# Will this change to a Trainium2 kernel pass its check?

The kernel runs 3 model parts in a row (fnetl, yuan, dsdec) on the 8 cores of one Trainium2 chip. It is written with Tile and Bass and kept as a source tree under src/, which a build step joins into one file. The check builds it, runs it in the instruction-level simulator with the race detector on, and compares the outputs with a reference. The source before the change passes.

## The change

~~~diff
--- a/src/common/constants.py
+++ b/src/common/constants.py
@@ -1,5 +1,6 @@
 import numpy as np
 from concourse import bass, mybir
+from src.common import warm
 from src.common.stream import Load
 COPY = mybir.ActivationFunctionType.Copy
 IDENT, TURN_Y, CAUSAL, TURN_D, BLOCKS, WIDTH = 0, 128, 256, 376, 440, 444
@@ -42,6 +43,7 @@
 def identities(kit):
     nc, dve, pool, a = kit.nc, kit.dve, kit.pool, kit.arena
     dve.hold(nc.gpsimd, dve.tick(nc.vector.memset(a["ONES_B"][:], 1.0)))
+    dve.hold(nc.tensor, warm.start(kit))
     nc.vector.memset(a["EPS"][:], 1e-6)
     for out in (a["CB"][:, :128], a["IDF"][:]):
         ins = nc.gpsimd.affine_select(out, a["ONES_B"][:], [[-1, 128]], mybir.AluOpType.is_equal, 0.0, channel_multiplier=1)
--- a/src/common/plan.py
+++ b/src/common/plan.py
@@ -24,6 +24,7 @@
 PLACES = {
     "CB": ("K", 0, (128, 444), bf),
     "ONES_B": ("K", 1280, (128, 128), bf),
+    "ZEROS": ("K", 4960, (128, 256), bf),
     "IDF": ("K", 1536, (128, 128), f32),
     "VECB": ("K", 2048, (128, 108), bf),
     "YGA": ("K", 2272, (128, 16), f32),
@@ -84,7 +85,7 @@
     "WO": ("B", 24576, (128, 2, 2048), bf),
     "WDN": ("C", 0, (128, 6, 2048), bf),
     "ZR": ("W12", 0, (128, 8, 40), bf),
-    "LNZ": ("K", 4960, (128, 80), f32),
+    "LNZ": ("K", 5472, (128, 80), f32),
     "RATEZ": ("W9", 0, (128, 8, 40), f32),
     "CRS": ("W1", 0, (128, 2, 320), f32),
     "GZ": ("C", 2560, (128, 8, 320), bf),
--- /dev/null
+++ b/src/common/warm.py
@@ -0,0 +1,8 @@
+def start(kit):
+    return kit.dve.tick(kit.nc.vector.memset(kit.arena["ZEROS"][:], 0.0))
+def fill(kit, bank, count):
+    a, out = kit.arena, kit.arena.bank(bank, 256)
+    for _ in range(count):
+        ins = kit.nc.tensor.matmul(out, a["ONES_B"][:], a["ZEROS"][:], start=True, stop=True)
+    return kit.pe.tick(ins)
+
--- a/src/dsdec/stage_out.py
+++ b/src/dsdec/stage_out.py
@@ -4,6 +4,7 @@
 def run(kit):
     nc, a, pe, act, dve = kit.nc, kit.arena, kit.pe, kit.act, kit.dve
     with kit.section("dsdec_out") as s:
+        kit.stream.feed(until="WD3:0", after=(kit.pool, kit.pool.tick(nc.gpsimd.nop())))
         turned = a.bank(2, 2 * KC * B, dtype=mybir.dt.bfloat16).rearrange("p (h k t) -> p h k t", h=2, k=KC)
         for head in range(2):
             for k in range(KC):
--- a/src/fnetl/dft.py
+++ b/src/fnetl/dft.py
@@ -1,5 +1,5 @@
 from concourse import mybir
-from src.common import constants
+from src.common import constants, warm
 from src.common.layout import cols
 from src.fnetl.config import KD, KP, KT, ROWS
 CT_BANKS = ((0, range(3)), (1, range(3, KT)))
@@ -26,6 +26,7 @@
 def partial_sums(kit, s, identity):
     nc, a, pe, act, dve, hold = kit.nc, kit.arena, kit.pe, kit.act, kit.dve, kit.stream.hold
     pt = a["PT"]
+    warm.fill(kit, P_BANKS[0], 18)
     kit.pool.hold(nc.tensor, identity)
     turned = turned_rows(kit)
     for i in range(KT):
--- a/src/fnetl/stage_ffn.py
+++ b/src/fnetl/stage_ffn.py
@@ -1,5 +1,5 @@
 from concourse import mybir
-from src.common import constants, evacuate, norm
+from src.common import constants, evacuate, norm, warm
 from src.common.constants import vec
 from src.common.layout import cols
 from src.fnetl.config import EVEN, HALF, KD, KF, ODD, ROWS, part_of
@@ -100,14 +100,16 @@
         pair = (m, m + 1)
         kit.pe.tick(down_products(kit, EVEN, pair, [kit.arena.bank(EVEN_BANKS[n], ALL) for n in pair])[-1])
 def even_down(kit):
-    a, pe, act, dve = kit.arena, kit.pe, kit.act, kit.dve
+    nc, a, pe, act, dve = kit.nc, kit.arena, kit.pe, kit.act, kit.dve
     with kit.section("fnetl_even_down") as s:
         down(kit, s, EVEN, EVEN_BANKS, made=AHEAD)
+        act.hold(nc.tensor, 1)
+        warm.fill(kit, EVEN_BANKS[0], 5)
         kit.stream.feed(until="LAT2", after=(pe, 1))
         s.ends_all(pe, act, dve)
         FoldHalves(kit, ("WQ", range(FIRST_FOLDS, KD))).steps(KD)
         s.last()
-        s.ends(pe, *a.get("H1", "WD1"))
+        s.ends(pe, *a.get("H1", "WD1", "ZEROS", "ONES_B"))
         s.ends(act, *a.get("WQ", "FOLD", "YGA"))
         s.ends(dve, *a.get("YGA", "WQ", "FOLD"))
 
--- a/src/fnetl/stage_rows.py
+++ b/src/fnetl/stage_rows.py
@@ -17,9 +17,9 @@
         dft.partial_sums(kit, s, constants.identities(kit))
         s.last()
         s.ends(kit.pool, *a.get("CB", "IDF", "ONES_B"))
-        s.ends(kit.pe, *a.get("CB", "CT", "CTT", "X", "XH", "IMW", "CD", "SD", "PT"))
+        s.ends(kit.pe, *a.get("ZEROS", "ONES_B", "CB", "CT", "CTT", "X", "XH", "IMW", "CD", "SD", "PT"))
         s.ends(kit.act, *a.get("CTT", "PT"))
-        s.ends(kit.dve, *a.get("CB", "ONES_B", "EPS", "MASKS", "IMW", "CTT", "PT"))
+        s.ends(kit.dve, *a.get("CB", "ONES_B", "ZEROS", "EPS", "MASKS", "IMW", "CTT", "PT"))
         s.ends_all(kit.pe, kit.act, kit.dve)
 def run(kit):
     nc, a, pe, act, dve, pool = kit.nc, kit.arena, kit.pe, kit.act, kit.dve, kit.pool
--- a/src/yuan/attend.py
+++ b/src/yuan/attend.py
@@ -79,6 +79,7 @@
     nc, a, pe, act, dve = kit.nc, kit.arena, kit.pe, kit.act, kit.dve
     p, heads = Projection(kit), [Head(kit, 0), Head(kit, 1)]
     folds = FoldHalves(kit, ("WV", range(KZ)))
+    p.blocks(s)
     for j in range(4):
         p.raw(j)
     s.ends(pe, *a.get("GZ", "WK", "WQ"))
@@ -98,12 +99,12 @@
     p.turn(2)
     folds.steps(2)
     p.turn_leaves(2, act)
-    p.blocks(s)
     act.hold(nc.tensor, p.turned[1][1])
     dve.hold(nc.tensor, p.products[2])
     heads[0].score()
     p.turn(3)
-    dve.hold(nc.tensor, p.by_block)
+    kit.pool.hold(nc.tensor, p.by_block)
+    dve.hold(nc.tensor, folds.added[-1])
     act.hold(nc.tensor, p.rates_out)
     p.values(0)
     heads[0].maxima()
--- a/src/yuan/project.py
+++ b/src/yuan/project.py
@@ -15,8 +15,8 @@
     def blocks(self, s):
         kit, a = self.kit, self.kit.arena
         by_block = a["GZC"][:].rearrange("p k (r t) -> p k r t", r=8)
-        self.by_block = kit.dve.tick(kit.nc.vector.tensor_copy(by_block, self.z.rearrange("p r k t -> p k r t")))
-        s.ends(kit.dve, *a.get("GZ", "GZC"))
+        self.by_block = kit.pool.tick(kit.nc.gpsimd.tensor_copy(by_block, self.z.rearrange("p r k t -> p k r t")))
+        s.ends(kit.pool, *a.get("GZ", "GZC"))
     def raw(self, j):
         name, head = ORDER[j]
         out = self.kit.arena.bank(RAW[j], T)
--- a/src/yuan/stage_finish.py
+++ b/src/yuan/stage_finish.py
@@ -18,13 +18,13 @@
         for part in range(2):
             bank = a.bank(BANKS[part], 320).rearrange("p (m t) -> p m t", m=KZ)
             n = dve.tick(nc.vector.tensor_tensor(y[:, :, :, part], bank, a["X2"][:, KZ * part : KZ * part + KZ, :], ADD))
+        kit.stream.feed(until="WD3:5", after=(dve, n), window=2)
         dve.hold(nc.tensor, n)
         rows = a.bank(2, 1024, rows=2 * ROWS, dtype=mybir.dt.bfloat16)
         for j in range(KZ):
             both = y[:, j].rearrange("p t h -> p (t h)")
             ins = nc.tensor.transpose(rows[:, 128 * j : 128 * j + 128], both, a["CB"][:, :128])
         pe.hold(nc.scalar, pe.tick(ins))
-        kit.stream.feed(until="WD3:5", after=(pe, pe.n), window=2)
         act.tick(nc.scalar.copy(a["Y1R"][:], rows))
         s.ends(act, a["Y1R"])
         s.last()
~~~

## Review

The change adds a ZEROS tile, warm-up matmuls, moved stream feeds and a Pool copy. What offsets does src/common/plan.py give the tiles of region K, and how large is that region?

~~~text
$ cat -n src/common/plan.py | sed -n '1,80p'
1	from concourse import mybir
2	bf, f32 = mybir.dt.bfloat16, mybir.dt.float32
3	REGIONS = {
4	    "K": 7552,
5	    "A": 44032,
6	    "B": 32768,
7	    "C": 24576,
8	    "D": 16384,
9	    "F": 27648,
10	    "H": 12288,
11	    "OUT": 10240,
12	    "IN": 10240,
13	    "W1": 2560,
14	    "W2": 6144,
15	    "W6": 4864,
16	    "W7": 1280,
17	    "W8": 1280,
18	    "W9": 1664,
19	    "W11": 4096,
20	    "W12": 768,
21	    "W13": 1920,
22	    "W14": 2304,
23	}
24	PLACES = {
25	    "CB": ("K", 0, (128, 444), bf),
26	    "ONES_B": ("K", 1280, (128, 128), bf),
27	    "IDF": ("K", 1536, (128, 128), f32),
28	    "VECB": ("K", 2048, (128, 108), bf),
29	    "YGA": ("K", 2272, (128, 16), f32),
30	    "EPS": ("K", 2336, (128, 1), f32),
31	    "TURN3": ("K", 2368, (128, 2), bf),
32	    "COS2": ("K", 2400, (128, 320), bf),
33	    "SIN2": ("K", 3040, (128, 320), bf),
34	    "M3": ("K", 3680, (128, 128), bf),
35	    "STAT": ("K", 4064, (128, 64), f32),
36	    "LNR": ("K", 4320, (128, 160), f32),
37	    "GCR": ("K", 4960, (3, 512), bf),
38	    "QP": ("K", 5984, (128, 5, 3, 32), bf),
39	    "IMW": ("K", 6944, (128, 2, 128), bf),
40	    "MASKS": ("K", 7488, (128, 3), f32),
41	    "X": ("A", 0, (128, 5, 512), bf),
42	    "CD": ("A", 5120, (128, 4, 1024), bf),
43	    "SD": ("A", 13312, (128, 4, 1024), bf),
44	    "CT": ("A", 21504, (80, 2, 2, 640), bf),
45	    "X1R": ("C", 0, (128, 2, 8, 40), f32),
46	    "CTT": ("A", 26624, (128, 5, 320), bf),
47	    "PT": ("A", 29824, (128, 4, 2, 160), bf),
48	    "XH": ("A", 32384, (80, 2, 512), bf),
49	    "PS": ("A", 34432, (128, 2, 8, 80), bf),
50	    "PX": ("W8", 0, (128, 8, 80), bf),
51	    "TABF": ("C", 8768, (128, 316), f32),
52	    "VECR": ("C", 10816, (128, 128), bf),
53	    "CSN": ("C", 11584, (80, 2, 4, 64), bf),
54	    "Y0R": ("W11", 2048, (128, 1024), bf),
55	    "H1": ("C", 12800, (128, 4, 640), bf),
56	    "WU1": ("D", 0, (128, 8, 512), bf),
57	    "WD1": ("D", 8192, (128, 4, 1024), bf),
58	    "FOLD": ("H", 0, (128, 4, 256), bf),
59	    "VS": ("W1", 0, (128, 8, 80), f32),
60	    "CV": ("W2", 0, (128, 8, 80), f32),
61	    "SQ": ("W2", 2560, (128, 8, 80), bf),
62	    "X1B0": ("W2", 3840, (128, 8, 40), bf),
63	    "X1B1": ("W2", 4480, (128, 8, 40), bf),
64	    "VB": ("W7", 0, (128, 8, 80), bf),
65	    "Y0T": ("W8", 0, (128, 8, 80), bf),
66	    "SUME": ("C", 17920, (128, 8, 320), bf),
67	    "CVE": ("C", 7680, (128, 8, 40), f32),
68	    "SQE": ("C", 8960, (128, 8, 40), bf),
69	    "VBE": ("C", 9600, (128, 8, 40), bf),
70	    "VSE": ("C", 10240, (128, 8, 40), f32),
71	    "SUM0": ("H", 2048, (128, 8, 320), bf),
72	    "SUM1": ("H", 7168, (128, 8, 320), bf),
73	    "OUT0": ("OUT", 0, (128, 8, 320), bf),
74	    "OUT1": ("OUT", 5120, (128, 8, 320), bf),
75	    "IN0": ("IN", 0, (128, 8, 320), bf),
76	    "IN1": ("IN", 5120, (128, 8, 320), bf),
77	    "GATE0": ("A", 0, (128, 8, 688), bf),
78	    "UP0": ("A", 11008, (128, 8, 688), bf),
79	    "GATE1": ("A", 22016, (128, 8, 688), bf),
80	    "UP1": ("A", 33024, (128, 8, 688), bf),
~~~

In region K of 7552 bytes GCR covers 4960 to 5984, so ZEROS at 4960 to 5472 and LNZ moved to 5472 to 5792 both lie over GCR, without touching each other or QP at 5984. Which files make up src/, so that the stream and section code can be opened?

~~~text
$ wc -l src/*
     1 src/NAME
   206 src/build.py
    33 src/common/arena.py
    67 src/common/constants.py
    27 src/common/evacuate.py
    81 src/common/exchange.py
    15 src/common/fold.py
    20 src/common/kit.py
    14 src/common/layout.py
    13 src/common/lines.py
    53 src/common/norm.py
   169 src/common/plan.py
    33 src/common/section.py
    60 src/common/stream.py
    24 src/dsdec/config.py
    29 src/dsdec/loads.py
    42 src/dsdec/new_token.py
   124 src/dsdec/stage_attend.py
    56 src/dsdec/stage_cache.py
    82 src/dsdec/stage_ffn.py
    31 src/dsdec/stage_finish.py
    34 src/dsdec/stage_out.py
   109 src/dsdec/stage_queries.py
    23 src/fnetl/config.py
    84 src/fnetl/dft.py
    17 src/fnetl/loads.py
   112 src/fnetl/stage_ffn.py
    59 src/fnetl/stage_norm.py
    40 src/fnetl/stage_rows.py
     5 src/main.py
   112 src/schedule.py
   143 src/yuan/attend.py
    20 src/yuan/config.py
    23 src/yuan/enter.py
    19 src/yuan/loads.py
    36 src/yuan/prepare.py
    79 src/yuan/project.py
    23 src/yuan/stage_attention.py
    92 src/yuan/stage_ffn.py
    33 src/yuan/stage_finish.py
    36 src/yuan/stage_norm.py
  2279 total
~~~

The file src/common/stream.py is named by the import in constants.py. What does feed do with until, after and window, and on which engine are its loads issued?

~~~text
$ cat -n src/common/stream.py | sed -n '1,80p'
1	from collections import namedtuple
2	RING = 7
3	Load = namedtuple("Load", "key target dst src")
4	Ticket = namedtuple("Ticket", "section sem value")
5	def kilobytes(load):
6	    return load.dst.free_nbytes() / 1024
7	class Stream:
8	    def __init__(self, tc):
9	        self.nc = tc.nc
10	        self.sems = [tc.alloc_semaphore(f"stream_{i}") for i in range(RING)]
11	        self.counts = [0] * RING
12	        self.turn = 0
13	        self.section = None
14	        self.group = []
15	        self.pending, self.tickets = [], {}
16	        self.sides = [tc.alloc_semaphore(f"stream_side{i}") for i in range(2)]
17	    def enter(self, section):
18	        self.section, self.counts = section, [0] * RING
19	    def plan(self, *lists):
20	        for loads in lists:
21	            self.pending += loads
22	    def feed(self, size=None, *, until=None, after=None, window=None):
23	        if after:
24	            after[0].hold(self.nc.sync, after[1])
25	        if until:
26	            size = sum(map(kilobytes, self.pending[: 1 + max(i for i, x in enumerate(self.pending) if x.key == until)]))
27	        while self.pending and size >= kilobytes(self.pending[0]) - 0.01:
28	            load = self.pending.pop(0)
29	            size -= kilobytes(load)
30	            self.start(load, window)
31	    def aside(self, engine, loads, lane):
32	        for load in loads:
33	            engine.dma_start(load.dst, load.src).then_inc(self.sides[lane], 16)
34	        for load in loads:
35	            self.section.at(self.sides[lane], 16 * len(loads), (load.target,))
36	            self.tickets[load.key] = [Ticket(self.section, self.sides[lane], 16 * len(loads))]
37	    def start(self, load, window=None):
38	        engine = self.nc.sync
39	        if self.group and self.group[-1].key != load.key:
40	            self.close()
41	        i = self.turn % RING
42	        for before in (RING, window):
43	            j = (self.turn - before) % RING if before else i
44	            if before and not self.group and self.counts[j]:
45	                engine.wait_ge(self.sems[j], self.counts[j])
46	        engine.dma_start(load.dst, load.src).then_inc(self.sems[i], 16)
47	        self.counts[i] += 16
48	        self.group.append(load)
49	    def close(self):
50	        if self.group:
51	            i = self.turn % RING
52	            self.section.at(self.sems[i], self.counts[i], {id(load.target): load.target for load in self.group}.values())
53	            self.tickets.setdefault(self.group[0].key, []).append(Ticket(self.section, self.sems[i], self.counts[i]))
54	            self.group = []
55	            self.turn += 1
56	    def hold(self, engine, *keys):
57	        self.close()
58	        for ticket in (t for key in keys for t in self.tickets[key]):
59	            if ticket.section is self.section:
60	                engine.wait_ge(ticket.sem, ticket.value)
~~~

stream.py shows feed holding nc.sync on a tick, then issuing loads on nc.sync over a ring of 7 semaphores, and entries of the section record each load's end. What does a section do on entry and exit with ends, ends_all, at and last?

~~~text
$ cat -n src/common/section.py | sed -n '1,33p'
1	class Section:
2	    def __init__(self, kit, name):
3	        self.kit, self.done = kit, {}
4	        self.guard = kit.tc.tile_critical(name=name, done=self.done)
5	    def __enter__(self):
6	        for line in self.kit.lines:
7	            line.n = 0
8	        self.kit.arena.touched.clear()
9	        self.kit.arena.used.clear()
10	        self.kit.stream.enter(self)
11	        self.guard.__enter__()
12	        return self
13	    def ends(self, line, *tensors):
14	        self.at(line.sem, line.n, tensors)
15	    def ends_all(self, *lines):
16	        for line in lines:
17	            self.ends(line, *(self.kit.arena.banks[i] for i in sorted(self.kit.arena.touched)))
18	    def at(self, sem, value, tensors):
19	        self.done.setdefault((sem, value), []).extend(t[:] for t in tensors)
20	    def last(self):
21	        for line in self.kit.lines:
22	            if line.n:
23	                line.chain()
24	                line.tick(line.engine.nop())
25	                self.at(line.sem, line.n, ())
26	    def __exit__(self, *exc):
27	        self.kit.stream.close()
28	        listed = {t.name for tensors in self.done.values() for t in tensors}
29	        missing = {name for name in self.kit.arena.used if self.kit.arena.placed[name].name not in listed}
30	        assert exc[0] or not missing, f"done= leaves out {sorted(missing)}: the section would drain"
31	        for line in self.kit.lines:
32	            assert exc[0] or not line.n or (line.sem, line.n) in self.done, "last() is missing"
33	        return self.guard.__exit__(*exc)
~~~

Section entry clears line counts and exit requires each used tile in done. In yuan/attend.py, which GZ and GZC readers and writers, and which pool and dve ticks, surround the moved p.blocks line?

~~~text
$ cat -n src/yuan/attend.py | sed -n '68,143p'
68	        kit.pe.hold(engine, full)
69	        for j, (first, rows) in enumerate(TT):
70	            ins = copy(a["PTT"][:rows, self.head, j, : T - first], flat[:rows, STARTS[j] : STARTS[j] + T - first])
71	        return line.tick(ins)
72	    def mix(self):
73	        a, out = self.kit.arena, self.kit.arena.bank(MIXED[self.head], T)
74	        for j, (first, rows) in enumerate(TT):
75	            v = a["V"][:rows, j, 128 * self.head : 128 * self.head + 128]
76	            ins = self.kit.nc.tensor.matmul(out[:, first:], v, a["PTT"][:rows, self.head, j, : T - first], start=j == 0, stop=j == 2)
77	        return self.kit.pe.tick(ins)
78	def run(kit, s, output):
79	    nc, a, pe, act, dve = kit.nc, kit.arena, kit.pe, kit.act, kit.dve
80	    p, heads = Projection(kit), [Head(kit, 0), Head(kit, 1)]
81	    folds = FoldHalves(kit, ("WV", range(KZ)))
82	    for j in range(4):
83	        p.raw(j)
84	    s.ends(pe, *a.get("GZ", "WK", "WQ"))
85	    p.scale_tables()
86	    p.product(0)
87	    p.product(1)
88	    folds.steps(2)
89	    p.product(2)
90	    folds.steps(2)
91	    p.product(3)
92	    folds.steps(2)
93	    p.turn(0)
94	    p.turn(1)
95	    p.turn_leaves(0, act)
96	    p.turn_leaves(1, act)
97	    p.rates(4)
98	    p.turn(2)
99	    folds.steps(2)
100	    p.turn_leaves(2, act)
101	    p.blocks(s)
102	    act.hold(nc.tensor, p.turned[1][1])
103	    dve.hold(nc.tensor, p.products[2])
104	    heads[0].score()
105	    p.turn(3)
106	    dve.hold(nc.tensor, p.by_block)
107	    act.hold(nc.tensor, p.rates_out)
108	    p.values(0)
109	    heads[0].maxima()
110	    p.values_leave(0, act)
111	    p.turn_leaves(3, dve)
112	    heads[0].exponentials()
113	    act.hold(nc.tensor, p.values_out[0][1])
114	    p.values(1)
115	    p.values_leave(1, act)
116	    act.hold(nc.tensor, p.turned[2][1])
117	    dve.hold(nc.tensor, p.turned[3][1])
118	    heads[1].score()
119	    heads[1].maxima()
120	    heads[1].exponentials()
121	    p.values(2)
122	    s.ends(pe, *a.get("GZC", "WV"))
123	    heads[0].normalise()
124	    p.values_leave(2, dve)
125	    act.hold(nc.tensor, heads[0].raised[0])
126	    full = heads[0].turn()
127	    turned = heads[0].turned_leave(full, act, nc.scalar)
128	    heads[1].normalise()
129	    for line, count in p.values_out:
130	        line.hold(nc.tensor, count)
131	    act.hold(nc.tensor, turned)
132	    mixed = heads[0].mix()
133	    full = heads[1].turn()
134	    turned = heads[1].turned_leave(full, dve, nc.vector)
135	    pe.hold(nc.scalar, mixed)
136	    act.hold(nc.tensor, act.tick(nc.scalar.copy(a["MIX"][:, 0, :], a.bank(MIXED[0], T))))
137	    for m in range(AHEAD // 2):
138	        output(0, m)
139	    dve.hold(nc.tensor, turned)
140	    pe.hold(nc.scalar, heads[1].mix())
141	    for m in range(AHEAD // 2, AHEAD):
142	        output(0, m)
143	    return act.tick(nc.scalar.copy(a["MIX"][:, 1, :], a.bank(MIXED[1], T)))
~~~

In yuan/project.py, what does self.z view, and which tile does values read?

~~~text
$ cat -n src/yuan/project.py | sed -n '1,79p'
1	from concourse import mybir
2	from src.common.constants import TURN_Y
3	from src.yuan.config import KZ, SCALE, T, TT
4	MULT = mybir.AluOpType.mult
5	ORDER = (("WK", 0), ("WQ", 0), ("WK", 1), ("WQ", 1))
6	RAW, TURNED = (0, 1, 2, 3), (6, 7, 6, 7)
7	VALUES = ((4, 0), (4, 256), (7, 0))
8	class Projection:
9	    def __init__(self, kit):
10	        self.kit, a = kit, kit.arena
11	        self.z = a["GZ"][:].rearrange("p r (k t) -> p r k t", k=KZ)
12	        self.full, self.products, self.turns, self.turned, self.values_full, self.values_out = [], [], [], [], [], []
13	        self.rate = a["RATEZ"][:].rearrange("p r t -> p (r t)")
14	        self.column = a["STAT"][:, 56:59]
15	    def blocks(self, s):
16	        kit, a = self.kit, self.kit.arena
17	        by_block = a["GZC"][:].rearrange("p k (r t) -> p k r t", r=8)
18	        self.by_block = kit.dve.tick(kit.nc.vector.tensor_copy(by_block, self.z.rearrange("p r k t -> p k r t")))
19	        s.ends(kit.dve, *a.get("GZ", "GZC"))
20	    def raw(self, j):
21	        name, head = ORDER[j]
22	        out = self.kit.arena.bank(RAW[j], T)
23	        for k in range(KZ):
24	            w = self.kit.arena[name][:, k, 128 * head : 128 * head + 128]
25	            ins = self.kit.nc.tensor.matmul(out, w, self.z[:, :, k, :], start=k == 0, stop=k == KZ - 1)
26	        self.full.append(self.kit.pe.tick(ins))
27	    def scale_tables(self):
28	        for c, table in enumerate(self.kit.arena.get("COS2", "SIN2")):
29	            ins = self.kit.nc.vector.tensor_tensor(self.kit.arena["CRS"][:, c, :], table[:], self.rate, MULT)
30	        self.kit.dve.tick(ins)
31	        self.kit.dve.chain()
32	    def product(self, j):
33	        kit, nc, a = self.kit, self.kit.nc, self.kit.arena
34	        kit.pe.hold(nc.vector, self.full[j])
35	        for c in range(2):
36	            ins = nc.vector.tensor_tensor(a[f"AB{j // 2}"][:, j % 2, c, :], a.bank(RAW[j], T), a["CRS"][:, c, :], MULT)
37	        self.products.append(kit.dve.tick(ins))
38	    def rates(self, bank):
39	        kit, nc = self.kit, self.kit.nc
40	        out = kit.arena.bank(bank, len(TT))
41	        for i, (first, count) in enumerate(TT):
42	            ins = nc.tensor.matmul(out[:count, i : i + 1], self.rate[:1, first : first + count], kit.arena["IDF"][:1, :1], start=True, stop=True)
43	        kit.pe.hold(nc.scalar, kit.pe.tick(ins))
44	        nc.scalar.copy(self.column[:120, 0:2], out[:120, 0:2])
45	        self.rates_out = kit.act.tick(nc.scalar.copy(self.column[:80, 2:3], out[:80, 2:3]))
46	    def turn(self, j):
47	        kit, nc, a = self.kit, self.kit.nc, self.kit.arena
48	        if j >= 2:
49	            line, count = self.turned[j - 2]
50	            line.hold(nc.tensor, count)
51	        kit.dve.hold(nc.tensor, self.products[j])
52	        out, ab = a.bank(TURNED[j], T), a[f"AB{j // 2}"][:, j % 2]
53	        nc.tensor.matmul(out, a["CB"][:, :128], ab[:, 0, :], start=True, stop=False)
54	        ins = nc.tensor.matmul(out, a["CB"][:, TURN_Y : TURN_Y + 128], ab[:, 1, :], start=False, stop=True)
55	        self.turns.append(kit.pe.tick(ins))
56	    def turn_leaves(self, j, line):
57	        kit, nc = self.kit, self.kit.nc
58	        out, scale = kit.arena.bank(TURNED[j], T), SCALE if ORDER[j][0] == "WQ" else 1.0
59	        kit.pe.hold(line.engine, self.turns[j])
60	        scaled = nc.scalar.mul if line is kit.act else nc.vector.tensor_scalar_mul
61	        self.turned.append((line, line.tick(scaled(kit.arena["QK"][:, j, :], out, scale))))
62	    def values(self, i):
63	        kit, (first, count), (bank, at) = self.kit, TT[i], VALUES[i]
64	        out = kit.arena.bank(bank, 256, rows=count, at=at)
65	        for k in range(KZ):
66	            z = kit.arena["GZC"][:, k, first : first + count]
67	            ins = kit.nc.tensor.matmul(out, z, kit.arena["WV"][:, k, :], start=k == 0, stop=k == KZ - 1)
68	        self.values_full.append(kit.pe.tick(ins))
69	    def values_leave(self, i, line):
70	        kit, nc, count, (bank, at) = self.kit, self.kit.nc, TT[i][1], VALUES[i]
71	        kit.pe.hold(line.engine, self.values_full[i])
72	        kit.act.hold(line.engine, self.rates_out)
73	        scaled = nc.scalar.mul if line is kit.act else nc.vector.tensor_scalar_mul
74	        ins = scaled(kit.arena["V"][:count, i, :], kit.arena.bank(bank, 256, rows=count, at=at), self.column[:count, i : i + 1])
75	        self.values_out.append((line, line.tick(ins)))
76	def keys(kit, head):
77	    return kit.arena["QK"][:, ORDER.index(("WK", head)), :]
78	def queries(kit, head):
79	    return kit.arena["QK"][:, ORDER.index(("WQ", head)), :]
~~~

Open hazards: the Pool copy of GZ against folds.added, absolute pe and act counts after warm.fill, and ZEROS beside GCR and LNZ. In fnetl/stage_ffn.py, what does down, called in even_down, read with made=AHEAD?

~~~text
$ cat -n src/fnetl/stage_ffn.py | sed -n '1,80p'
1	from concourse import mybir
2	from src.common import constants, evacuate, norm
3	from src.common.constants import vec
4	from src.common.layout import cols
5	from src.fnetl.config import EVEN, HALF, KD, KF, ODD, ROWS, part_of
6	from src.yuan.prepare import FoldHalves
7	GELU, ALU = mybir.ActivationFunctionType.Gelu_apprx_tanh, mybir.AluOpType
8	ALL = 8 * HALF
9	BIAS_BANK = 7
10	EVEN_BANKS, AHEAD = (5, 6, 7, 0, 1, 2, 3, 4), 6
11	FIRST_FOLDS = 4
12	def residual(kit):
13	    nc, a, dve, pool = kit.nc, kit.arena, kit.dve, kit.pool
14	    both = a["STAT"][:, 0:KD]
15	    dve.hold(nc.gpsimd, dve.tick(nc.vector.tensor_tensor(both, vec(kit, "fnetl_b_a0"), vec(kit, "fnetl_b_m0down"), ALU.add)))
16	    for part in (ODD, EVEN):
17	        x, rate = a["X1R"][:, part], part_of(a["LNR"][:, 80 : 80 + ROWS], part)
18	        pool.tick(nc.gpsimd.tensor_tensor(x, part_of(a["CV"][:], part), norm.over(rate, KD), ALU.mult))
19	        pool.chain()
20	        pool.tick(nc.gpsimd.tensor_tensor(x, x, norm.along(both, HALF), ALU.add))
21	def bias_of(kit):
22	    return kit.arena["STAT"][:, KD : KD + KF]
23	def hidden_bias(kit):
24	    nc, a, pe, dve = kit.nc, kit.arena, kit.pe, kit.dve
25	    column, sums = vec(kit, "fnetl_b_a0"), a.bank(BIAS_BANK, KF)
26	    for m in range(KF):
27	        for k in range(KD):
28	            ins = nc.tensor.matmul(sums[:, m : m + 1], a["WU1"][:, k, cols(m)], column[:, k : k + 1], start=k == 0, stop=k == KD - 1)
29	    pe.hold(nc.vector, pe.tick(ins))
30	    return dve.tick(nc.vector.tensor_tensor(bias_of(kit), sums, vec(kit, "fnetl_b_m0up"), ALU.add))
31	def up(kit, part, banks, meanwhile=None):
32	    nc, a, pe, act = kit.nc, kit.arena, kit.pe, kit.act
33	    got, out = a[f"IN{part}"][:].rearrange("p r (k t) -> p r k t", k=KD), a["H1"][:, :, ALL * part : ALL * part + ALL]
34	    filled = []
35	    for m in range(KF):
36	        for k in range(KD):
37	            ins = nc.tensor.matmul(a.bank(banks[m], ALL), a["WU1"][:, k, cols(m)], got[:, :, k, :], start=k == 0, stop=k == KD - 1)
38	            if m == k == 0:
39	                pe.tick(ins)
40	        full = pe.tick(ins)
41	        if meanwhile:
42	            meanwhile(m)
43	        pe.hold(nc.scalar, full)
44	        filled.append(act.tick(nc.scalar.activation(out[:, m, :], a.bank(banks[m], ALL), GELU, bias=bias_of(kit)[:, m : m + 1])))
45	    return filled
46	def down_products(kit, part, blocks, outs, filled=None):
47	    nc, a = kit.nc, kit.arena
48	    hidden = a["H1"][:, :, ALL * part : ALL * part + ALL]
49	    for i, ks in enumerate((range(KF // 2), range(KF // 2, KF))):
50	        done = []
51	        if filled and blocks[0] == 0:
52	            kit.stream.hold(nc.tensor, f"WD1:{i}")
53	        for m, out in zip(blocks, outs):
54	            for k in ks:
55	                if filled and m == 0:
56	                    kit.act.hold(nc.tensor, filled[k])
57	                ins = nc.tensor.matmul(out, a["WD1"][:, k, cols(m)], hidden[:, k, :], start=k == 0, stop=k == KF - 1)
58	            done.append(ins)
59	    return done
60	def down(kit, s, part, banks, filled=None, made=0, meanwhile=None):
61	    def product(blocks, outs):
62	        return down_products(kit, part, blocks, outs, filled)
63	    evacuate.by_receiver(kit, s, KD, banks, product, per_part=KD, tokens=HALF, part=part, made=made, after_pair=meanwhile)
64	def odd(kit):
65	    nc, a, pe, act, dve, pool = kit.nc, kit.arena, kit.pe, kit.act, kit.dve, kit.pool
66	    with kit.section("fnetl_ffn") as s:
67	        residual(kit)
68	        s.ends(pool, a["X1R"])
69	        bias_done = hidden_bias(kit)
70	        constants.cast_tables_rest(kit)
71	        s.ends(dve, *a.get("TABF", "CB"))
72	        nc.scalar.preload_act_table(GELU)
73	        kit.stream.feed(until="CSN", after=(pe, 2))
74	        pe.hold(nc.gpsimd, 2)
75	        pool.chain()
76	        pool.tick(nc.gpsimd.nop())
77	        dve.hold(nc.tensor, bias_done)
78	        filled = up(kit, ODD, (0, 1, 2, 3))
79	        down(kit, s, ODD, (4, 5, 6, 7, 0, 1, 2, 3), filled)
80	        s.ends_all(pe, act, dve)
~~~

In fnetl/dft.py, which banks are P_BANKS and CT_BANKS, and do any waits there use absolute pe, act or dve counts that warm.fill shifts?

~~~text
$ cat -n src/fnetl/dft.py | sed -n '1,80p'
1	from concourse import mybir
2	from src.common import constants
3	from src.common.layout import cols
4	from src.fnetl.config import KD, KP, KT, ROWS
5	CT_BANKS = ((0, range(3)), (1, range(3, KT)))
6	P_BANKS = (2, 3, 4, 5)
7	V_BANKS = (6, 7, 0, 1)
8	W_BANKS = (2, 3)
9	PAIR = 2 * ROWS
10	def turned_rows(kit):
11	    nc, a, pe, done = kit.nc, kit.arena, kit.pe, []
12	    kit.stream.hold(nc.tensor, "CT")
13	    for bank, blocks in CT_BANKS:
14	        turned, at = a.bank(bank, 2 * PAIR * len(blocks), dtype=mybir.dt.bfloat16), 0
15	        for i in blocks:
16	            for c in range(2):
17	                for w in range(2):
18	                    ins = nc.tensor.transpose(turned[:, at : at + ROWS], a["CT"][:, c, w, cols(i)], a["CB"][:ROWS, :ROWS])
19	                    at += ROWS
20	        line, engine, copy = (kit.act, nc.scalar, nc.scalar.copy) if bank else (kit.dve, nc.vector, nc.vector.tensor_copy)
21	        pe.hold(engine, pe.tick(ins))
22	        done.append((line, line.tick(copy(a["CTT"][:, blocks.start : blocks.stop, :].rearrange("p i n -> p (i n)"), turned))))
23	    return done
24	def pair_of(kit, bank):
25	    return kit.arena.bank(bank, 2 * PAIR).rearrange("p (w m t) -> p w m t", w=2, m=2)
26	def partial_sums(kit, s, identity):
27	    nc, a, pe, act, dve, hold = kit.nc, kit.arena, kit.pe, kit.act, kit.dve, kit.stream.hold
28	    pt = a["PT"]
29	    kit.pool.hold(nc.tensor, identity)
30	    turned = turned_rows(kit)
31	    for i in range(KT):
32	        if i % 2 == 0:
33	            hold(nc.tensor, f"X{i}")
34	        for (line, count), (_, blocks) in zip(turned, CT_BANKS):
35	            if i == blocks.start:
36	                line.hold(nc.tensor, count)
37	        for m in range(KP):
38	            ins = nc.tensor.matmul(a.bank(P_BANKS[m], 2 * PAIR), a["X"][:, i, cols(m)], a["CTT"][:, i, :], start=i == 0, stop=i == KT - 1)
39	            if i == KT - 1:
40	                pe.tick(ins)
41	    ready = []
42	    for m in range(KP):
43	        both = a.bank(P_BANKS[m], 2 * PAIR).rearrange("p (c n) -> p c n", c=2)
44	        line, copy, scaled = (act, nc.scalar.copy, nc.scalar.mul) if m % 2 else (dve, nc.vector.tensor_copy, nc.vector.tensor_scalar_mul)
45	        pe.hold(line.engine, pe.n - KP + 1 + m)
46	        copy(pt[:, m, 0, :], both[:, 0, :])
47	        ready.append((line, line.tick(scaled(pt[:, m, 1, :], both[:, 1, :], -1.0))))
48	    masked = constants.masked_identities(kit, identity)
49	    for k in range(KP):
50	        if k == KP - 1:
51	            hold(nc.tensor, "XH")
52	            dve.hold(nc.tensor, masked)
53	            for m in range(KP):
54	                for w in range(2):
55	                    out, x, ones = pair_of(kit, V_BANKS[m])[:, w], a["XH"][:, w, cols(m)], a["IMW"][:ROWS, :, :ROWS]
56	                    nc.tensor.matmul(out, x, ones, start=False, stop=False, skip_group_check=True)
57	        line, count = ready[k]
58	        line.hold(nc.tensor, count)
59	        for c, place in enumerate(("CD", "SD")):
60	            if k % 2 == 0:
61	                hold(nc.tensor, f"{place}{k}")
62	            last = k == KP - 1 and c == 1
63	            for m in range(KD):
64	                ins = nc.tensor.matmul(
65	                    pair_of(kit, V_BANKS[m % KP])[:, :, m // KP, :], a[place][:, k, cols(m)], pt[:, k, c, :],
66	                    start=k == c == 0 and m < KP, stop=last, skip_group_check=True,
67	                )
68	                if last and m >= KP:
69	                    line, copy = (dve, nc.vector.tensor_copy) if m % 2 else (act, nc.scalar.copy)
70	                    pe.hold(line.engine, pe.tick(ins))
71	                    line.tick(copy(a["PS"][:, :, m % KP :: KP, :], pair_of(kit, V_BANKS[m % KP])))
72	    s.ends(act, a["PS"])
73	    s.ends(dve, a["PS"])
74	def whole_sums(kit, s, meanwhile):
75	    nc, a, pe = kit.nc, kit.arena, kit.pe
76	    banks = [a.bank(bank, 4 * ROWS) for bank in W_BANKS]
77	    half = lambda ap, h: ap[:, 4 * h : 4 * h + 4, :].rearrange("p m t -> p (m t)")
78	    for h, bank in enumerate(banks):
79	        for w in range(2):
80	            nc.tensor.matmul(bank, a["IMW"][:, w, :], half(a["PS"][:, w], h), start=w == 0, stop=False)
~~~

P_BANKS starts at bank 2, EVEN_BANKS at bank 5; by_block now ticks Pool. Open still: which engine evacuates bank 5 and under which act tick, and what FoldHalves records. Which engine does each add in yuan/prepare.py, and is added a list of dve counts?

~~~text
$ cat -n src/yuan/prepare.py | sed -n '1,36p'
1	from concourse import mybir
2	from src.yuan.config import KZ
3	ALU = mybir.AluOpType
4	RING = 4
5	class FoldHalves:
6	    def __init__(self, kit, *pieces):
7	        self.kit, self.todo, self.added = kit, [(place, k) for place, blocks in pieces for k in blocks], []
8	    def steps(self, count):
9	        kit, nc = self.kit, self.kit.nc
10	        for _ in range(min(count, len(self.todo))):
11	            (place, k), n = self.todo.pop(0), len(self.added)
12	            w, high = kit.arena[place], kit.arena["FOLD"][:, n % RING, :]
13	            if k == 0 or n == 0:
14	                kit.stream.hold(nc.scalar, place)
15	            if n >= RING:
16	                kit.dve.hold(nc.scalar, self.added[n - RING])
17	            low, high_gain = (kit.arena["YGA"][:, at : at + 1] for at in (k, k + KZ))
18	            kit.act.hold(nc.vector, kit.act.tick(nc.scalar.mul(high, w[:, k + KZ, :], high_gain)))
19	            self.added.append(kit.dve.tick(nc.vector.scalar_tensor_tensor(w[:, k, :], w[:, k, :], low, high, ALU.mult, ALU.add)))
20	def turn_angles(kit, banks):
21	    nc, a, pe, dve = kit.nc, kit.arena, kit.pe, kit.dve
22	    with kit.section("yuan_angles") as s:
23	        turned = []
24	        for c, bank in enumerate(banks):
25	            out = a.bank(bank, 320)
26	            for i in range(4):
27	                for half in (slice(0, 64), slice(64, 128)):
28	                    ins = nc.tensor.matmul(out[half, 80 * i : 80 * i + 80], a["CSN"][:, c, i, :], a["CB"][:80, :80], start=True, stop=True)
29	            turned.append((out, pe.tick(ins)))
30	        for (out, count), place in zip(turned, a.get("COS2", "SIN2")):
31	            pe.hold(nc.vector, count)
32	            dve.tick(nc.vector.tensor_copy(place[:], out))
33	        s.last()
34	        s.ends(pe, *a.get("CSN", "CB"))
35	        s.ends(dve, *a.get("COS2", "SIN2"))
36	        s.ends_all(pe, dve)
~~~

In evacuate.py, which engine empties the first bank of the list and with which tick, so that act.hold 1 in even_down can be judged?

~~~text
$ cat -n src/common/evacuate.py | sed -n '1,27p'
1	from src.common import fold
2	def by_receiver(kit, s, blocks, banks, product, *, per_part, tokens, part=0, made=0, after_pair=None, after_part=None):
3	    nc, a, pe = kit.nc, kit.arena, kit.pe
4	    left = []
5	    for first in range(0, blocks, 2):
6	        pair, outs = (first, first + 1), []
7	        for m in pair:
8	            if m >= len(banks):
9	                line, count = left[m - len(banks)]
10	                line.hold(nc.tensor, count)
11	            outs.append(a.bank(banks[m % len(banks)], 8 * tokens))
12	        full = [pe.tick(ins) for ins in product(pair, outs)] if first >= made else [0, 0]
13	        for m, out, count in zip(pair, outs, full):
14	            line, engine = (kit.dve, nc.vector) if m % 2 else (kit.act, nc.scalar)
15	            copy = nc.vector.tensor_copy if m % 2 else nc.scalar.copy
16	            if count:
17	                pe.hold(engine, count)
18	            to = fold.part_view(kit, part + m // per_part, per_part)
19	            left.append((line, line.tick(copy(to[:, :, m % per_part, :], out.rearrange("p (s t) -> p s t", s=8)))))
20	        if after_pair:
21	            after_pair(first)
22	        if first % per_part == per_part - 2:
23	            whole = part + first // per_part
24	            s.ends(kit.act, a[f"OUT{whole}"])
25	            s.ends(kit.dve, a[f"OUT{whole}"])
26	            if after_part:
27	                after_part(whole)
~~~

evacuate.py gives bank 5 to act at tick 1, the count even_down waits for, and added holds dve ticks. Open: whether every engine of a section waits for its tiles, Pool included. Which pages in docs/ state how engines enter a critical section with done?

~~~text
$ grep -rnE 'tile_critical|done=' docs
(library or docs, not printed)
~~~

The grep pointed to 02-tile.md lines 118 to 160 for sections with done: values count from the entry, and Tile adds no waits between the instructions of a body. What do the full lines say about engines waiting at entry?

~~~text
$ cat -n docs/trainium-docs/programming-models/02-tile.md | sed -n '116,165p'
(library or docs, not printed)
~~~

02-tile.md answers for sections with done: Tile holds an instruction of the body until previous work on the tensors it touches is over (line 153), and raises the body's wait_ge values on a listed semaphore by what that semaphore had counted when the section began (line 157). Between the instructions of a body Tile adds no waits (line 118), so those remain the kernel's. Left open are build.py and the library's collective code, which were not read. Does the changed kernel pass the check?

## Verdict

1. The change adds ZEROS and warm-up matmuls, moves the GZC copy to Pool and starts WD3 loads earlier.
2. Memory: ZEROS takes K 4960 to 5472 and LNZ 5472 to 5792, so they are disjoint. GCR (4960 to 5984) overlaps both; section exit requires each used tile in done, and by 02-tile.md 154 tensors that alloc_sbuf_tensor_at put on the same bytes under different `name` arguments are aliases (unless the kernel builds the handle itself), whose accesses Tile orders where no body is open and at the borders of a body.
3. Warm-up in dft: PE waits for the ZEROS tick, which follows the ONES_B memset on dve. Bank 2 is then restarted on PE, and dft.py 45 uses relative counts.
4. Warm-up in even_down: evacuate.py 14 to 19 empties bank 5 as act tick 1, the count PE waits for. The fill follows down, so pe tick 1 stays the last pair's.
5. GZC, the weightiest risk: the dve wait on by_block also covered the WV folds. Eight fold steps precede values(0); PE now waits for Pool and for added[-1], a dve count (prepare.py 19). Pool's wait for earlier work on GZ comes from Tile (02-tile.md 153), and s.ends lists GZ and GZC under Pool.
6. WD3: the loads are listed by close. In yuan_finish nc.sync waits for dve n.
7. Open, weighed as small: build.py's joining of warm.py and Pool's collective waits were not read. Likely passes.

Forecast: passes.

## The check

~~~text
tile_stack_fnetl_yuan_dsdec.py: 40 modules, 2129 lines
Relative error of output 0 in the simulator: 3.311e-03
Relative error of output 1 in the simulator: 6.543e-03
Relative error of output 2 in the simulator: 7.509e-03
1 passed
~~~

## What the pass rests on

The changed kernel passed, with relative errors 3.311e-03, 6.543e-03 and 7.509e-03, so the verdict holds. The copy's move to Pool split one dve wait in two: Pool for GZC, dve for the WV folds. Does the check fail once the second wait, the least visible replacement, is gone?

The wait on folds.added[-1] in yuan/attend.py keeps PE from reading WV in values(0) before dve has written the last fold. Formerly the dve tick of by_block came after those folds and covered them. Without it, the last dve tick awaited by PE is products[3], which precedes the last four fold steps, and the act ticks awaited cover at most the early folds through the ring of 4. Pool's tick says nothing of WV. The race detector should report an unordered dve write and PE read of WV.

~~~diff
--- a/src/yuan/attend.py
+++ b/src/yuan/attend.py
@@ -104,7 +104,6 @@
     heads[0].score()
     p.turn(3)
     kit.pool.hold(nc.tensor, p.by_block)
-    dve.hold(nc.tensor, folds.added[-1])
     act.hold(nc.tensor, p.rates_out)
     p.values(0)
     heads[0].maxima()
~~~

Likely a data race: RaceCondition in yuan_attention on WV, between a dve fold in prepare.py line 19 and a PE matmul of values in project.py line 67. The build likely succeeds.

~~~text
tile_stack_fnetl_yuan_dsdec.py: 40 modules, 2128 lines
E   concourse.bass_interp.WorkerRaceCondition: Worker process crashed during simulation: 3 (exit code 1), 5 (exit code 1), 6 (exit code 1), 7 (exit code 1), 8 (exit code 1)
E   Worker 3 raised bass_rust.RaceCondition: Single-core race (core 2)
E   READ(timed_kernel/WV_104) without proper synchronization with prior op WRITE(timed_kernel/WV_104) which is DVE instruction #75, but this READ is only synchronized with DVE instructions through #74.
E   Prior Instruction I-1331 : DVE TensorScalarPtr wait:S[line_act]>=63 out=[dt.bfloat16@timed_kernel/WV_104_set+1024:[[4096, 128], [1, 256]]] in=[dt.bfloat16@timed_kernel/WV_104_set+1024:[[4096, 128], [1, 256]], dt.float32@timed_kernel/YGA_652_set+4:[[16, 128], [1, 1]], dt.bfloat16@timed_kernel/FOLD_935_set:[[1024, 128], [1, 256]]] op0=AluOpType.mult reverse0=False op1=AluOpType.add reverse1=False apply_transpose=False is_tensor_scalar_addr=False is_scalar_tensor_tensor=True is_tensor_tensor_scan=False negate_second_output=False  update:S[line_dve]++1 layer=timed_kernel
E   Current Instruction I-1385 :  PE Matmult out=[dt.float32@bank4_set:[[512, 120], [1, 256]]] in=[dt.bfloat16@timed_kernel/WV_104_set+1024:[[4096, 128], [1, 256]], dt.bfloat16@timed_kernel/GZC_1264_set+1280:[[2560, 128], [1, 120]]] start_tensor_calc=False stop_tensor_calc=False tile_size=(128, 128) tile_position=(0, 0)  layer=timed_kernel
E   Prior WRITE AP: PhysicalAccessPattern(ap=[[4096, 128], [1, 256]], offset=1024, dtype=dt.bfloat16, dynamic_ap_info=None, memref='timed_kernel/WV_104', memsetref='timed_kernel/WV_104_set', shape_register=None, bass_ap=None)
E   Current READ AP: PhysicalAccessPattern(ap=[[4096, 128], [1, 256]], offset=1024, dtype=dt.bfloat16, dynamic_ap_info=None, memref='timed_kernel/WV_104', memsetref='timed_kernel/WV_104_set', shape_register=None, bass_ap=None)
E   Shadow view of prior WRITE:717
E   Shadow view of current READ:717
E   Prior Instruction Traceback:
E     File "test_sim_stack_fnetl_yuan_dsdec.py", line 1161, in test_tile_stack_fnetl_yuan_dsdec
E       _rtest()
E     File "test_sim_stack_fnetl_yuan_dsdec.py", line 867, in test_tile_stack_fnetl_yuan_dsdec
E       _ret = tile_stack_fnetl_yuan_dsdec_kernel(tc, ins, outs)
E     File "src/main.py:5, in tile_stack_fnetl_yuan_dsdec_kernel
E       schedule__run(tc, ins, outs)
E     File "src/schedule.py:27, in schedule__run
E       schedule__yuan(kit)
E     File "src/schedule.py:62, in schedule__yuan
E       yuan_stage_attention__run(kit)
E     File "src/yuan/stage_attention.py:16, in yuan_stage_attention__run
E       mixed = yuan_attend__run(kit, s, output)
E     File "src/yuan/attend.py:93, in yuan_attend__run
E       folds.steps(2)
E     File "src/yuan/prepare.py:19, in steps
E       self.added.append(kit.dve.tick(nc.vector.scalar_tensor_tensor(w[:, k, :], w[:, k, :], low, high, yuan_prepare__ALU.mult, yuan_prepare__ALU.add)))
E   Current Instruction Traceback:
E     File "test_sim_stack_fnetl_yuan_dsdec.py", line 1161, in test_tile_stack_fnetl_yuan_dsdec
E       _rtest()
E     File "test_sim_stack_fnetl_yuan_dsdec.py", line 867, in test_tile_stack_fnetl_yuan_dsdec
E       _ret = tile_stack_fnetl_yuan_dsdec_kernel(tc, ins, outs)
E     File "src/main.py:5, in tile_stack_fnetl_yuan_dsdec_kernel
E       schedule__run(tc, ins, outs)
E     File "src/schedule.py:27, in schedule__run
E       schedule__yuan(kit)
E     File "src/schedule.py:62, in schedule__yuan
E       yuan_stage_attention__run(kit)
E     File "src/yuan/stage_attention.py:16, in yuan_stage_attention__run
E       mixed = yuan_attend__run(kit, s, output)
E     File "src/yuan/attend.py:108, in yuan_attend__run
...
E     File "src/yuan/project.py:67, in values
E       ins = kit.nc.tensor.matmul(out, z, kit.arena["WV"][:, k, :], start=k == 0, stop=k == yuan_config__KZ - 1)
E   caused by RuntimeError: in instruction I-1385: OpDebugInfo(OpDebugInfoData { op_name: None, tensorizer_id: None, filename: Some("tile_stack_fnetl_yuan_dsdec.py"), lineno: Some(1665), bass_funcname: Some("yuan_project__Projection.values"), kernel_name: Some("test_tile_stack_fnetl_yuan_dsdec:timed_kernel"), 
E   (The other workers' errors are in this exception's `raised`, and on stderr.)
1 failed
~~~

## Why

In src/yuan/attend.py the old wait of PE on by_block did two things: that dve tick came after the WV folds, so it covered both GZC and WV. With the GZC copy on Pool (src/yuan/project.py), PE waits before values(0) for Pool's by_block tick and for folds.added[-1] on line_dve; this version passed. With the latter wait deleted, the check raised RaceCondition on WV: PE's matmul was synchronized with DVE only through instruction 74, while the fold's write was instruction 75. The runs do not isolate the Pool wait, the ZEROS warm-ups or the WD3 feeds. In the source before the change and in the passing version, PE awaited, before values(0), a dve tick at or after the last WV fold; without such a wait, that read raced.

Read before the verdict: src/common/plan.py:1-80, src/common/stream.py:1-80, src/common/section.py:1-33, src/yuan/attend.py:68-143, src/yuan/project.py:1-79, src/fnetl/stage_ffn.py:1-80, src/fnetl/dft.py:1-80, src/yuan/prepare.py:1-36, src/common/evacuate.py:1-27, docs/trainium-docs/programming-models/02-tile.md:116-165.
